# Will this change to a Trainium2 kernel pass its check?

The kernel runs 3 model parts in a row (ditl, mixerb, mamba370) on the 8 cores of one Trainium2 chip. It is written with Tile and Bass and kept as a source tree under src/, which a build step joins into one file. The check builds it, runs it in the instruction-level simulator with the race detector on, and compares the outputs with a reference. The source before the change passes.

## The change

~~~diff
--- a/src/common/exchange.py
+++ b/src/common/exchange.py
@@ -1,14 +1,15 @@
-ARRIVED = 16
-ROWS = "R (S a) i c -> S (R a) i c"
-TILE = "R (S a) c -> S (R a) c"
+ARRIVED = LEFT = 16
+ROWS = "R (S a) c -> S (R a) c"
 SPREAD = "R (m a) c -> S (R a) m c"
 SLOTS = "R p m -> S p R m"
-def scatter_rows(k, out, src, arrival):
-    k.pool.remote_dma_broadcast_einops(out, src, remote_sem=arrival, local_sem=k.sent, rearrange=ROWS)
-def scatter_tile(k, out, src, arrival):
-    k.pool.remote_dma_broadcast_einops(out, src, remote_sem=arrival, local_sem=k.sent, rearrange=TILE)
-def spread_rows(k, out, src, arrival):
-    k.pool.remote_dma_broadcast_einops(out, src, remote_sem=arrival, local_sem=k.sent, repeat=SPREAD, sizes={"a": 16})
-def gather_slots(k, out, src, arrival):
-    k.pool.remote_dma_broadcast_einops(out, src, remote_sem=arrival, local_sem=k.sent, repeat=SLOTS)
+def send(k, c, out, src, name, **pattern):
+    local = getattr(k.L, name, None)
+    c.sent += 16 * (local is None)
+    k.pool.remote_dma_broadcast_einops(out, src, remote_sem=getattr(k.X, name), local_sem=local or k.sent, **pattern)
+def scatter_tile(k, c, out, src, name):
+    send(k, c, out, src, name, rearrange=ROWS)
+def spread_rows(k, c, out, src, name):
+    send(k, c, out, src, name, repeat=SPREAD, sizes={"a": 16})
+def gather_slots(k, c, out, src, name):
+    send(k, c, out, src, name, repeat=SLOTS)
 
--- a/src/common/kit.py
+++ b/src/common/kit.py
@@ -3,15 +3,16 @@
 F32, BF16 = mybir.dt.float32, mybir.dt.bfloat16
 ALU, ACT, AX = mybir.AluOpType, mybir.ActivationFunctionType, mybir.AxisListType
 HALVES = (1, 0)
-def open_kit(tc, ins, t, banks, arrivals):
+def open_kit(tc, ins, t, banks, arrivals, gates):
     nc = tc.nc
     k = SimpleNamespace(tc=tc, nc=nc, ins=ins, t=t, banks=banks, pe=nc.tensor, act=nc.scalar, dve=nc.vector, pool=nc.gpsimd, sp=nc.sync)
     for n in ("PE", "ACT", "DVE", "POOL"):
         setattr(k, n, tc.alloc_semaphore("count_" + n.lower()))
     k.X = SimpleNamespace(**{n: tc.alloc_semaphore("x_" + n, fresh=True) for n in arrivals})
+    k.L = SimpleNamespace(**{n: tc.alloc_semaphore("l_" + n) for n in gates})
     return k
 def start_counts(k):
-    return SimpleNamespace(pe=0, act=0, dve=0, pool=0, bank=[(k.PE, 0)] * 8, rs=[0] * 8)
+    return SimpleNamespace(pe=0, act=0, dve=0, pool=0, sent=0, bank=[(k.PE, 0)] * 8, rs=[0] * 8)
 def f32(k, b, n=512, p=128):
     return k.banks[:p, b, :n]
 def bf16(k, b, n=1024, p=128):
--- a/src/ditl/attention.py
+++ b/src/ditl/attention.py
@@ -14,7 +14,7 @@
         p.matmul(f32(k, u), lhsT=t.qT[hs, q0:q0 + 128], rhs=t.kT[hs, :], start=True, stop=True).then_inc(k.PE, 1)
     c.pe += 4
     c.scores = c.pe - 3
-def weigh(k, c, half, between=None):
+def weigh(k, c, half, behind):
     t, p, v, p0, a0, d0 = k.t, k.pe, k.dve, c.pe, c.act, c.dve
     g = lambda n: getattr(t, n + str(half))
     mx, sm, rc, mix, pr, pT = *(g(n) for n in ("mx", "sm", "rc", "mix")), t.pr, t.pT
@@ -25,7 +25,7 @@
         k.act.wait_ge(k.DVE, d0 + M_AT[u])
         k.act.activation(pr[:, u, :], f32(k, u), ACT.Exp, bias=mx[:, u:u + 1], accum_out=sm[:, u:u + 1]).then_inc(k.ACT, 1)
     def transposed(u):
-        p.wait_ge(k.ACT, a0 + e_at[u])
+        p.wait_ge(k.ACT, a0 + 1 + u)
         p.wait_ge(*(c.bank[T_BANK[u]] if u < 2 else (k.DVE, d0 + C_AT[u - 2])))
         for kt in range(4):
             mm = p.transpose(bf16(k, T_BANK[u % 2])[:, kt * 128:kt * 128 + 128], pr[:, u, kt * 128:kt * 128 + 128], t.id[:])
@@ -34,7 +34,7 @@
         v.wait_ge(k.PE, p0 + T_AT[u])
         if u >= 2:
             v.wait_ge(k.PE, p0 + A_AT[u - 2])
-        v.tensor_copy(pT[:, u % 2].rearrange("p t c -> p (t c)"), bf16(k, T_BANK[u % 2], 512)).then_inc(k.DVE, 1)
+        v.tensor_copy(pT[:, 0, u % 2].rearrange("p t c -> p (t c)"), bf16(k, T_BANK[u % 2], 512)).then_inc(k.DVE, 1)
     def result(u):
         if u == 0:
             p.wait_ge(k.ACT, c.val)
@@ -44,82 +44,73 @@
             p.wait_ge(k.DVE, d0 + X_AT[0])
         hs = slice(u % 2 * 64, u % 2 * 64 + 64)
         for kt in range(4):
-            mm = p.matmul(f32(k, 6)[:, u * 64:u * 64 + 64], lhsT=pT[:, u % 2, kt, :], rhs=t.val[:, kt, hs], start=kt == 0, stop=kt == 3)
+            mm = p.matmul(f32(k, 6)[:, u * 64:u * 64 + 64], lhsT=pT[:, 0, u % 2, kt, :], rhs=t.val[:, kt, hs], start=kt == 0, stop=kt == 3)
         mm.then_inc(k.PE, 1)
     def normalized(i):
         s = slice(2 * i, 2 * i + 2)
-        v.wait_ge(k.ACT, a0 + e_at[2 * i + 1])
+        v.wait_ge(k.ACT, a0 + 2 * i + 2)
         v.reciprocal(rc[:, s], sm[:, s]).then_inc(k.DVE, 1)
         v.wait_ge(k.DVE, d0 + X_AT[i] - 1)
         v.wait_ge(k.PE, p0 + A_AT[2 * i + 1])
         v.tensor_tensor(mix[:, i, :].rearrange("p (h e) -> p h e", h=2), f32(k, 6)[:, i * 128:i * 128 + 128].rearrange("p (h e) -> p h e", h=2),
                         rc[:, s].unsqueeze(2).to_broadcast([128, 2, 64]), ALU.mult).then_inc(k.DVE, 1)
         k.pool.wait_ge(k.DVE, d0 + X_AT[i])
-        exchange.scatter_tile(k, g("mixR")[:, i, :], mix[:, i, :], getattr(k.X, f"mix{half}{'ab'[i]}"))
-    extra = int(between is not None)
-    e_at = (1, 2, 3 + extra, 4 + extra)
-    exponential(0), exponential(1)
-    if between:
-        c.act = a0 + 2
-        between(k, c)
-    exponential(2), exponential(3)
+        exchange.scatter_tile(k, c, g("mixR")[:, i, :], mix[:, i, :], f"mix{half}{'ab'[i]}")
+    for u in range(4):
+        exponential(u)
+    c.act = a0 + 4
+    behind(k, c)
     maximum(0), maximum(1), maximum(2), copied(0), maximum(3), copied(1), normalized(0), copied(2), copied(3), normalized(1)
     transposed(0), transposed(1), result(0), transposed(2), result(1), transposed(3), result(2), result(3)
-    c.pe, c.act, c.dve = p0 + 8, a0 + 4 + extra, d0 + 12
-    c.bank[0:4] = [(k.ACT, a0 + e_at[u]) for u in range(4)]
+    c.pe, c.dve = p0 + 8, d0 + 12
+    c.bank[0:4] = [(k.ACT, a0 + 1 + u) for u in range(4)]
     c.bank[4], c.bank[7], c.bank[6] = (k.DVE, d0 + C_AT[2]), (k.DVE, d0 + C_AT[3]), (k.DVE, d0 + 12)
-def heads(i):
-    return [(n, 2 * i + n, slice(64 * n, 64 * n + 64)) for n in range(2)]
-def tile_scores(k, c, half, i):
-    t, p, v, p0, a0, d0 = k.t, k.pe, k.dve, c.pe, c.act, c.dve
+def prepare(k, c, half):
+    t, p, v, a0, d0 = k.t, k.pe, k.dve, c.act, c.dve
     mx, sm = getattr(t, f"mx{half}"), getattr(t, f"sm{half}")
-    p.wait_ge(k.DVE, c.qT)
-    q0 = half * 256 + i * 128
-    for n, u, hs in heads(i):
-        p.wait_ge(*c.bank[n])
-        p.matmul(f32(k, n), lhsT=t.qT[hs, q0:q0 + 128], rhs=t.kT[hs, :], start=True, stop=True).then_inc(k.PE, 1)
-        v.wait_ge(k.PE, p0 + 1 + n)
-        v.tensor_reduce(mx[:, u:u + 1], f32(k, n), AX.X, ALU.max, negate=True).then_inc(k.DVE, 1)
-        k.act.wait_ge(k.DVE, d0 + 1 + n)
-        k.act.activation(t.pr[:, u, :], f32(k, n), ACT.Exp, bias=mx[:, u:u + 1], accum_out=sm[:, u:u + 1]).then_inc(k.ACT, 1)
-        c.bank[n] = (k.ACT, a0 + 1 + n)
-    c.pe, c.act, c.dve = p0 + 2, a0 + 2, d0 + 2
-    c.tile_e = a0 + 1
-def tile_transposes(k, c, i):
-    for n, u, _ in heads(i):
-        k.pe.wait_ge(k.ACT, c.tile_e + n)
-        k.pe.wait_ge(*c.bank[T_BANK[n]])
-        for kt in range(4):
-            mm = k.pe.transpose(bf16(k, T_BANK[n])[:, kt * 128:kt * 128 + 128], k.t.pr[:, u, kt * 128:kt * 128 + 128], k.t.id[:])
+    scores(k, c, half)
+    for u in range(4):
+        v.wait_ge(k.PE, c.scores + u)
+        v.tensor_reduce(mx[:, u:u + 1], f32(k, u), AX.X, ALU.max, negate=True).then_inc(k.DVE, 1)
+        k.act.wait_ge(k.DVE, d0 + 1 + u)
+        k.act.activation(t.pr[:, u, :], f32(k, u), ACT.Exp, bias=mx[:, u:u + 1], accum_out=sm[:, u:u + 1]).then_inc(k.ACT, 1)
+        c.bank[u] = (k.ACT, a0 + 1 + u)
+    c.act, c.dve = a0 + 4, d0 + 4
+    c.early = (a0 + 1, c.pe + 1)
+def transposes(k, c):
+    p = k.pe
+    for b in range(2):
+        p.wait_ge(*c.bank[T_BANK[b]])
+        for u in (2 * b, 2 * b + 1):
+            p.wait_ge(k.ACT, c.early[0] + u)
+            for kt in range(4):
+                mm = p.transpose(bf16(k, T_BANK[b])[:, (u % 2) * 512 + kt * 128:(u % 2) * 512 + kt * 128 + 128], k.t.pr[:, u, kt * 128:kt * 128 + 128], k.t.id[:])
         mm.then_inc(k.PE, 1)
-    c.tile_t = c.pe + 1
+    c.early = (c.early[0], c.pe + 1)
     c.pe += 2
-def tile_copies(k, c):
-    for n in range(2):
-        k.dve.wait_ge(k.PE, c.tile_t + n)
-        k.dve.tensor_copy(k.t.pT[:, n].rearrange("p t c -> p (t c)"), bf16(k, T_BANK[n], 512)).then_inc(k.DVE, 1)
-        c.bank[T_BANK[n]] = (k.DVE, c.dve + 1 + n)
-    c.tile_c = c.dve + 1
-    c.dve += 2
-def tile_results(k, c, half, i):
-    t, p, v, d0 = k.t, k.pe, k.dve, c.dve
+def results(k, c, half):
+    t, p, v, p0, d0 = k.t, k.pe, k.dve, c.pe, c.dve
     g = lambda n: getattr(t, n + str(half))
-    s = slice(2 * i, 2 * i + 2)
+    for i in range(2):
+        v.wait_ge(k.PE, c.early[1] + i)
+        v.tensor_copy(t.pT[:, i].rearrange("p u t c -> p (u t c)"), bf16(k, T_BANK[i])).then_inc(k.DVE, 1)
+        v.reciprocal(g("rc")[:, 2 * i:2 * i + 2], g("sm")[:, 2 * i:2 * i + 2]).then_inc(k.DVE, 1)
+        c.bank[T_BANK[i]] = (k.DVE, d0 + 2 * i + 1)
     p.wait_ge(*c.bank[6])
-    for n, u, hs in heads(i):
-        p.wait_ge(k.DVE, c.tile_c + n)
-        for kt in range(4):
-            mm = p.matmul(f32(k, 6)[:, n * 64:n * 64 + 64], lhsT=t.pT[:, n, kt, :], rhs=t.val[:, kt, hs], start=kt == 0, stop=kt == 3)
+    for i in range(2):
+        p.wait_ge(k.DVE, d0 + 2 * i + 1)
+        for u in range(2):
+            hs = slice(64 * u, 64 * u + 64)
+            for kt in range(4):
+                mm = p.matmul(f32(k, 6)[:, i * 128 + u * 64:i * 128 + u * 64 + 64], lhsT=t.pT[:, i, u, kt, :], rhs=t.val[:, kt, hs], start=kt == 0, stop=kt == 3)
         mm.then_inc(k.PE, 1)
-    c.pe += 2
-    v.wait_ge(k.ACT, c.tile_e + 1)
-    v.reciprocal(g("rc")[:, s], g("sm")[:, s]).then_inc(k.DVE, 1)
-    v.wait_ge(k.DVE, d0 + 1)
-    v.wait_ge(k.PE, c.pe)
-    v.tensor_tensor(g("mix")[:, i, :].rearrange("p (h e) -> p h e", h=2), f32(k, 6)[:, 0:128].rearrange("p (h e) -> p h e", h=2),
-                    g("rc")[:, s].unsqueeze(2).to_broadcast([128, 2, 64]), ALU.mult).then_inc(k.DVE, 1)
-    c.dve = d0 + 2
+    v.wait_ge(k.DVE, d0 + 4)
+    v.wait_ge(k.PE, p0 + 2)
+    for i in range(2):
+        v.tensor_tensor(g("mix")[:, i, :].rearrange("p (h e) -> p h e", h=2), f32(k, 6)[:, i * 128:i * 128 + 128].rearrange("p (h e) -> p h e", h=2),
+                        g("rc")[:, 2 * i:2 * i + 2].unsqueeze(2).to_broadcast([128, 2, 64]), ALU.mult).then_inc(k.DVE, 1)
+        k.pool.wait_ge(k.DVE, d0 + 5 + i)
+        exchange.scatter_tile(k, c, g("mixR")[:, i, :], g("mix")[:, i, :], f"mix{half}{'ab'[i]}")
+    c.pe, c.dve = p0 + 2, d0 + 6
     c.bank[6] = (k.DVE, c.dve)
-    k.pool.wait_ge(k.DVE, c.dve)
-    exchange.scatter_tile(k, g("mixR")[:, i, :], g("mix")[:, i, :], getattr(k.X, f"mix{half}{'ab'[i]}"))
 
--- a/src/ditl/config.py
+++ b/src/ditl/config.py
@@ -4,7 +4,7 @@
 COND, BMA = 0, 8
 BQ, BK, BUP, BO, BDN, BMB = 0, 1, 2, 6, 14, 22
 GATE1, SHIFT2, SCALE2, GATE2 = 0, 8, 16, 24
-L_COND, L_X, L_WMA, L_WK, L_WQ, L_VB, L_PICK, L_WV, L_WMB, L_WO, L_WUP, L_WDN = 0, (1, 2, 4, 5), 3, 6, 7, 8, 9, 10, 11, 12, 13, 14
+L_COND, L_X, L_WMA, L_WK, L_WQ, L_VB, L_PICK, L_WV, L_WMB, L_WO, L_WUP, L_WDN = 0, (1, 2, 3, 4), 5, 6, 7, 8, 9, 10, 11, 12, 13, 14
 ON_ACT = 3
 END = 15
 def rows(src, n=None):
@@ -20,9 +20,9 @@
         [(t.vrowA[0:8, :], rows(g("cond")[0, :]))],
         x[0],
         x[1],
-        [(t.wmA[:], wm[:, :, bass.ds(pid * 256, 256)]), (t.vrowA2[:], rows(g("b_mod")[bass.ds(pid * 256, 256)]))],
         x[2],
         x[3],
+        [(t.wmA[:], wm[:, :, bass.ds(pid * 256, 256)]), (t.vrowA2[:], rows(g("b_mod")[bass.ds(pid * 256, 256)]))],
         [(t.wk[:], chunks(g("w_k")))],
         [(t.wq[:], chunks(g("w_q")))],
         vec + [(t.bv[:], rows(g("b_v")))],
--- a/src/ditl/finish.py
+++ b/src/ditl/finish.py
@@ -19,5 +19,5 @@
     c.bank[bank] = (k.DVE, d0 + 1)
 def send(k, c, half):
     k.pool.wait_ge(k.DVE, c.y0)
-    exchange.spread_rows(k, getattr(k.t, f"y0f{half}")[:], getattr(k.t, f"y0{half}")[:], getattr(k.X, f"y0{half}"))
+    exchange.spread_rows(k, c, getattr(k.t, f"y0f{half}")[:], getattr(k.t, f"y0{half}")[:], f"y0{half}")
 
--- a/src/ditl/mlp.py
+++ b/src/ditl/mlp.py
@@ -39,5 +39,5 @@
     c.bank[banks[0]], c.bank[banks[1]] = (k.ACT, c.act), (k.DVE, c.dve)
     k.pool.wait_ge(k.ACT, c.act)
     k.pool.wait_ge(k.DVE, c.dve)
-    exchange.scatter_tile(k, g("recv")[:, i, :], g("part")[:, i, :], getattr(k.X, f"rs{half}{'ab'[i]}"))
+    exchange.scatter_tile(k, c, g("recv")[:, i, :], g("part")[:, i, :], f"rs{half}{'ab'[i]}")
 
--- a/src/ditl/modulation.py
+++ b/src/ditl/modulation.py
@@ -37,14 +37,14 @@
             mm = k.pe.matmul(f32(k, bank)[:, m:m + 1], lhsT=w[:, kk, m * 128:m * 128 + 128], rhs=k.t.sc[:, kk:kk + 1], start=kk == 0, stop=kk == 7)
     mm.then_inc(k.PE, 1)
     c.pe += 1
-def send(k, c, mine, every, bias, bank, at, arrival):
+def send(k, c, mine, every, bias, bank, at, name):
     n = mine.shape[1]
     k.dve.wait_ge(k.PE, at)
     k.dve.tensor_tensor(mine[:], f32(k, bank, n), bias, ALU.add).then_inc(k.DVE, 1)
     c.dve += 1
     c.bank[bank] = (k.DVE, c.dve)
     k.pool.wait_ge(k.DVE, c.dve)
-    exchange.gather_slots(k, every[:], mine[:], arrival)
+    exchange.gather_slots(k, c, every[:], mine[:], name)
 GATE1, GATE1_BIAS, SCALE2, SHIFT2, GATE2, GATE2_BIAS = range(6)
 def gathered(k, c):
     t, v, d0 = k.t, k.dve, c.dve
--- a/src/ditl/norm2.py
+++ b/src/ditl/norm2.py
@@ -19,5 +19,5 @@
     c.act += 1
     c.bank[bt] = (k.ACT, c.act)
     k.pool.wait_ge(k.ACT, c.act)
-    exchange.gather_slots(k, g("h2")[:], g("h2T")[:].rearrange("p j s -> p (j s)"), getattr(k.X, f"h2{half}"))
+    exchange.gather_slots(k, c, g("h2")[:], g("h2T")[:].rearrange("p j s -> p (j s)"), f"h2{half}")
 
--- a/src/ditl/plan.py
+++ b/src/ditl/plan.py
@@ -11,7 +11,7 @@
     ("g1", [128, 8], F32), ("st", [128, 4, 2, 6], F32), ("mv", [128, 4, 2], F32), ("ve", [128, 4], F32), ("rs", [128, 4], F32),
     ("mcols", [128, 6, 8], F32), ("mhl", [128, 2, 6, 8], BF16), ("mrows", [128, 6, 256], F32), ("pick", [128, 48], BF16),
     ("qT", [128, 512], BF16), ("kT", [128, 512], BF16), ("val", [128, 4, 128], BF16),
-    ("pr", [128, 4, 512], BF16), ("pT", [128, 2, 4, 128], BF16),
+    ("pr", [128, 4, 512], BF16), ("pT", [128, 2, 2, 4, 128], BF16),
 ]
 def of_half(h):
     return [(n + str(h), s, d) for n, s, d in (
--- a/src/main.py
+++ b/src/main.py
@@ -21,7 +21,7 @@
 def tile_stack_ditl_mixerb_mamba370_kernel(tc, ins, outs):
     nc = tc.nc
     with arena.open_arena(nc, schedule.REGIONS) as (t, banks):
-        k = kit.open_kit(tc, ins, t, banks, schedule.ARRIVALS)
+        k = kit.open_kit(tc, ins, t, banks, schedule.ARRIVALS, schedule.GATES)
         k.ld, k.sent, k.end = stream.open_ring(k), tc.alloc_semaphore("sent"), tc.alloc_semaphore("end")
         done = {}
         with tc.tile_critical(name="layers", done=done):
--- a/src/mamba370/out.py
+++ b/src/mamba370/out.py
@@ -17,7 +17,7 @@
         k.dve.tensor_copy(t.bpart[:, i, 512:1024], f32(k, banks[2 * i + 1])).then_inc(k.DVE, 1)
         k.pool.wait_ge(k.ACT, a0 + 1 + i)
         k.pool.wait_ge(k.DVE, d0 + 1 + i)
-        exchange.scatter_tile(k, t.brecv[:, i, :], t.bpart[:, i, :], getattr(k.X, "b" + "ab"[i]))
+        exchange.scatter_tile(k, c, t.brecv[:, i, :], t.bpart[:, i, :], "b" + "ab"[i])
         c.bank[banks[2 * i]], c.bank[banks[2 * i + 1]] = (k.ACT, a0 + 1 + i), (k.DVE, d0 + 1 + i)
     c.pe, c.act, c.dve = p0 + 4, a0 + 2, d0 + 2
 def residual(k, c, x):
@@ -52,5 +52,5 @@
     c.dve = d0 + 4
     c.bank[bank], c.bank[bank2] = (k.DVE, d0 + 4), (k.DVE, d0 + 1)
     k.pool.wait_ge(k.DVE, c.dve)
-    exchange.spread_rows(k, t.y2f[:], t.y2[:], k.X.y2)
+    exchange.spread_rows(k, c, t.y2f[:], t.y2[:], "y2")
 
--- a/src/mamba370/rms.py
+++ b/src/mamba370/rms.py
@@ -24,7 +24,7 @@
     c.pe, c.act, c.dve, c.pool = p0 + 2, a0 + 1, d0 + 3, c.pool + 1
     c.bank[bs], c.bank[bt] = (k.DVE, d0 + 1), (k.DVE, d0 + 3)
     k.pool.wait_ge(k.DVE, c.dve)
-    exchange.gather_slots(k, t.xT[:], t.yxs[:], k.X.xT)
+    exchange.gather_slots(k, c, t.xT[:], t.yxs[:], "xT")
 def chunk(k, kk):
     x = k.t.xT[:].rearrange("p r (f q i a) -> p q f i r a", f=2, q=3, i=2)
     return x[:, kk // 2, kk % 2]
--- a/src/mixerb/channel_mlp.py
+++ b/src/mixerb/channel_mlp.py
@@ -39,7 +39,7 @@
         k.dve.tensor_copy(t.cpart[:, i, 512:768], f32(k, FIRST[i] + 1, 256)).then_inc(k.DVE, 1)
         k.pool.wait_ge(k.ACT, a0 + ROWS_AT[i])
         k.pool.wait_ge(k.DVE, d0 + 2 + i)
-        exchange.scatter_tile(k, t.crecv[:, i, :], t.cpart[:, i, :], getattr(k.X, f"c{b}{'ab'[i]}"))
+        exchange.scatter_tile(k, c, t.crecv[:, i, :], t.cpart[:, i, :], f"c{b}{'ab'[i]}")
         c.bank[FIRST[i]], c.bank[FIRST[i] + 1] = (k.ACT, a0 + ROWS_AT[i]), (k.DVE, d0 + 2 + i)
     wait(k, p, cfg.l_down(b))
     p.wait_ge(k.DVE, c.wcu[b])
@@ -68,5 +68,5 @@
     c.bank[bank] = (k.DVE, c.dve)
 def send(k, c, b, out):
     k.pool.wait_ge(k.DVE, c.xn)
-    exchange.spread_rows(k, out[:], getattr(k.t, f"xn{b}")[:], getattr(k.X, f"xn{b}"))
+    exchange.spread_rows(k, c, out[:], getattr(k.t, f"xn{b}")[:], f"xn{b}")
 
--- a/src/mixerb/token_norm.py
+++ b/src/mixerb/token_norm.py
@@ -7,5 +7,5 @@
     k.dve.wait_ge(k.ACT, c.tgb)
     ownernorm.scaled(k, c, x, g("trs")[:], t.tgb[:, 2 * b, :], t.tgb[:, 2 * b + 1, :], t.tmid[:], t.th[:], bank)
     k.pool.wait_ge(k.DVE, c.dve)
-    exchange.spread_rows(k, t.hA[:], t.th[:], getattr(k.X, f"th{b}"))
+    exchange.spread_rows(k, c, t.hA[:], t.th[:], f"th{b}")
 
--- a/src/schedule.py
+++ b/src/schedule.py
@@ -1,6 +1,6 @@
 from src.common import setup, stream, warm
 from src.common.arena import end_of
-from src.common.exchange import ARRIVED
+from src.common.exchange import ARRIVED, LEFT
 from src.common.kit import ALU, start_counts
 from src.ditl import attention, config as dcfg, finish, mlp, modulation as mod, norm1, norm2, oproj, plan as dplan, qkv
 from src.mamba370 import config as bcfg, conv, decay, fold as bfold, gate, link, mix, out as bout, plan as bplan, rms
@@ -17,34 +17,35 @@
 REGIONS = [RA, RL, RT, R0, R1, RM, R2, R3, RB]
 ARRIVALS = ["modA", "modB", "mix1a", "mix1b", "mix0a", "mix0b", "h21", "h20", "rs1a", "rs1b", "rs0a", "rs0b", "y01", "y00",
             "th0", "th1", "c0a", "c0b", "c1a", "c1b", "xn0", "xn1", "xT", "ba", "bb", "y2"]
+GATES = ["modA", "mix1b", "h21", "th0"]
 def emit(k):
     c = start_counts(k)
     c.wcu = [0, 0]
     t = k.t
+    static = dcfg.loads(k, 0)
+    k.at = stream.table([len(b) for b in static + mcfg.loads(k) + bcfg.loads(k, 0)])
+    stream.issue(k, k.act, static, 0, dcfg.ON_ACT)
+    stream.issue(k, k.sp, static, dcfg.ON_ACT, dcfg.L_WMA)
     pid = k.sp.partition_id()
     bundles = dcfg.loads(k, pid) + mcfg.loads(k) + bcfg.loads(k, pid)
-    k.at = stream.table([len(b) for b in bundles])
-    load = lambda a, b: stream.issue(k, k.sp, bundles, a, b)
-    stream.issue(k, k.act, bundles, 0, dcfg.ON_ACT)
-    load(dcfg.ON_ACT, dcfg.L_PICK)
+    def load(first, last, behind):
+        k.sp.wait_ge(getattr(k.L, behind), LEFT)
+        stream.issue(k, k.sp, bundles, first, last)
+    stream.issue(k, k.sp, bundles, dcfg.L_WMA, dcfg.L_PICK)
     ditl_front(k, c)
     k.sp.wait_ge(k.DVE, c.ident)
-    k.sp.wait_ge(k.X.modA, ARRIVED)
-    load(dcfg.L_PICK, dcfg.L_WUP)
-    k.sp.wait_ge(k.X.mix1b, ARRIVED)
-    load(dcfg.L_WUP, dcfg.END)
-    k.sp.wait_ge(k.X.h21, ARRIVED)
+    load(dcfg.L_PICK, dcfg.L_WUP, "modA")
+    load(dcfg.L_WUP, dcfg.END, "mix1b")
+    ditl_back(k, c)
     k.sp.wait_ge(k.PE, c.mod_read)
-    load(mcfg.FIRST, mcfg.l_down(0))
-    k.sp.wait_ge(k.X.th0, ARRIVED)
-    load(mcfg.l_down(0), len(bundles))
-    ditl_back(k, c)
+    load(mcfg.FIRST, mcfg.l_down(0), "h21")
     x = mixer(k, c)
+    load(mcfg.l_down(0), len(bundles), "th0")
     mamba(k, c, x)
     e = k.pool
     for n in ("y01", "y00", "xn1", "y2"):
         e.wait_ge(getattr(k.X, n), ARRIVED)
-    e.wait_ge(k.sent, 16 * len(ARRIVALS))
+    e.wait_ge(k.sent, c.sent)
     e.wait_ge(k.DVE, c.dve)
     e.wait_ge(k.ACT, c.act)
     e.wait_ge(k.PE, c.pe)
@@ -66,7 +67,7 @@
     at = c.pe
     mod.columns(k, c, dcfg.L_WMA, t.vrowA2[:], t.vcolA[:, 8:10], 5)
     k.dve.wait_ge(k.DVE, c.dve)
-    mod.send(k, c, t.mineA, t.mA, t.vcolA[:, dcfg.BMA:dcfg.BMA + 2], 4, at, k.X.modA)
+    mod.send(k, c, t.mineA, t.mA, t.vcolA[:, dcfg.BMA:dcfg.BMA + 2], 4, at, "modA")
     norm1.scale(k, c, 0, g - 1, ALU.add)
     warm.spin(k, c, 2, 7)
     norm1.scale(k, c, 1, g)
@@ -84,7 +85,7 @@
     c.mod_read = c.pe
     mod.columns(k, c, dcfg.L_WMB, t.vrowB2[:], t.vcolB[:, 22:26], 5)
     k.dve.wait_ge(k.DVE, c.dve)
-    mod.send(k, c, t.mineB, t.mB, t.vcolB[:, dcfg.BMB:dcfg.BMB + 4], 7, c.mod_read, k.X.modB)
+    mod.send(k, c, t.mineB, t.mB, t.vcolB[:, dcfg.BMB:dcfg.BMB + 4], 7, c.mod_read, "modB")
     attention.scores(k, c, 1)
     qkv.values(k, c)
     attention.weigh(k, c, 1, qkv.copy_values)
@@ -92,33 +93,28 @@
     bfold.constants(k, c)
     oproj.own_rows(k, c, 1, 3)
     own = c.pe
+    qkv.queries(k, c)
     mod.gathered(k, c)
-    qkv.queries(k, c)
     mod.along_rows(k, c, mod.GATE1, 2)
     rows1 = (k.ACT, c.act)
     oproj.prepare(k, c, 1, 3, own, rows1)
     mod.along_rows(k, c, mod.SCALE2, 5)
-    attention.tile_scores(k, c, 0, 0)
     warm.spin(k, c, 3, 7)
     oproj.emit(k, c, 1, 5, 3)
-    attention.tile_transposes(k, c, 0)
     norm2.statistics(k, c, 1, 2)
     norm2.emit(k, c, 1, 2, 5)
-    attention.tile_copies(k, c)
-    oproj.own_rows(k, c, 0, 3)
-    oproj.prepare(k, c, 0, 3, c.pe, rows1)
-    mod.along_rows(k, c, mod.GATE2, 2)
+    attention.prepare(k, c, 0)
+    oproj.own_rows(k, c, 0, 5)
+    oproj.prepare(k, c, 0, 5, c.pe, rows1)
+    mod.along_rows(k, c, mod.GATE2, 6)
     c.rows2 = (k.ACT, c.act)
-    attention.tile_results(k, c, 0, 0)
-    attention.tile_scores(k, c, 0, 1)
     finish.prepare(k, c, 1)
-    warm.spin(k, c, 6, 5)
+    attention.transposes(k, c)
+    warm.spin(k, c, 2, 5)
     mlp.up(k, c, 1, (2, 3))
     hid = c.hid
-    attention.tile_transposes(k, c, 1)
-    attention.tile_copies(k, c)
+    attention.results(k, c, 0)
     mlp.down(k, c, 1, 0, hid, (0, 1))
-    attention.tile_results(k, c, 0, 1)
     mlp.down(k, c, 1, 1, hid, (4, 5))
     mfold.columns(k, c, 6)
     mfold.token_rows(k, c, 0, 2)
~~~

## Review

The change moves the local semaphores of four sends to new gate semaphores, reorders loads and rewrites the attention of half 0. In what order does src/schedule.py emit loads and stages, and which regions and arrival names does it set?

~~~text
$ cat -n src/schedule.py | sed -n '1,80p'
1	from src.common import setup, stream, warm
2	from src.common.arena import end_of
3	from src.common.exchange import ARRIVED
4	from src.common.kit import ALU, start_counts
5	from src.ditl import attention, config as dcfg, finish, mlp, modulation as mod, norm1, norm2, oproj, plan as dplan, qkv
6	from src.mamba370 import config as bcfg, conv, decay, fold as bfold, gate, link, mix, out as bout, plan as bplan, rms
7	from src.mixerb import channel_mlp, channel_norm, config as mcfg, fold as mfold, plan as mplan, token_mix, token_norm
8	RA = (0, dplan.MODULATION)
9	RL = (0, bplan.LATE)
10	RT = (6144, mplan.ROWS)
11	R0 = (end_of(RA), setup.REGION + dplan.WEIGHTS + dplan.SMALL)
12	R1 = (end_of(R0), dplan.EARLY)
13	RM = (end_of(R0), mplan.ACTS)
14	R2 = (max(end_of(R1), end_of(RM)), dplan.of_half(1) + dplan.of_half(0))
15	R3 = (end_of(R2), dplan.RESULT + mplan.WEIGHTS + bplan.WEIGHTS)
16	RB = (R2[0], bplan.ACTS)
17	REGIONS = [RA, RL, RT, R0, R1, RM, R2, R3, RB]
18	ARRIVALS = ["modA", "modB", "mix1a", "mix1b", "mix0a", "mix0b", "h21", "h20", "rs1a", "rs1b", "rs0a", "rs0b", "y01", "y00",
19	            "th0", "th1", "c0a", "c0b", "c1a", "c1b", "xn0", "xn1", "xT", "ba", "bb", "y2"]
20	def emit(k):
21	    c = start_counts(k)
22	    c.wcu = [0, 0]
23	    t = k.t
24	    pid = k.sp.partition_id()
25	    bundles = dcfg.loads(k, pid) + mcfg.loads(k) + bcfg.loads(k, pid)
26	    k.at = stream.table([len(b) for b in bundles])
27	    load = lambda a, b: stream.issue(k, k.sp, bundles, a, b)
28	    stream.issue(k, k.act, bundles, 0, dcfg.ON_ACT)
29	    load(dcfg.ON_ACT, dcfg.L_PICK)
30	    ditl_front(k, c)
31	    k.sp.wait_ge(k.DVE, c.ident)
32	    k.sp.wait_ge(k.X.modA, ARRIVED)
33	    load(dcfg.L_PICK, dcfg.L_WUP)
34	    k.sp.wait_ge(k.X.mix1b, ARRIVED)
35	    load(dcfg.L_WUP, dcfg.END)
36	    k.sp.wait_ge(k.X.h21, ARRIVED)
37	    k.sp.wait_ge(k.PE, c.mod_read)
38	    load(mcfg.FIRST, mcfg.l_down(0))
39	    k.sp.wait_ge(k.X.th0, ARRIVED)
40	    load(mcfg.l_down(0), len(bundles))
41	    ditl_back(k, c)
42	    x = mixer(k, c)
43	    mamba(k, c, x)
44	    e = k.pool
45	    for n in ("y01", "y00", "xn1", "y2"):
46	        e.wait_ge(getattr(k.X, n), ARRIVED)
47	    e.wait_ge(k.sent, 16 * len(ARRIVALS))
48	    e.wait_ge(k.DVE, c.dve)
49	    e.wait_ge(k.ACT, c.act)
50	    e.wait_ge(k.PE, c.pe)
51	    e.nop().then_inc(k.end, 1)
52	    stored = {"y0f1": "y01", "y0f0": "y00", "y1f": "xn1", "y2f": "y2"}
53	    done = {(getattr(k.X, x), ARRIVED): [getattr(t, n)[:]] for n, x in stored.items()}
54	    done[(k.end, 1)] = [getattr(t, n)[:] for n in vars(t) if n not in stored] + [k.banks[:]]
55	    return done
56	def ditl_front(k, c):
57	    t = k.t
58	    setup.first(k, c)
59	    setup.rest(k, c)
60	    mod.silu_cond(k, c)
61	    norm1.stats_on_act(k, c, 0)
62	    norm1.stats(k, c, 1)
63	    g = c.pool
64	    norm1.stats(k, c, 2)
65	    mod.product(k, c, t.wmA, 2, dcfg.L_WMA, 4)
66	    at = c.pe
67	    mod.columns(k, c, dcfg.L_WMA, t.vrowA2[:], t.vcolA[:, 8:10], 5)
68	    k.dve.wait_ge(k.DVE, c.dve)
69	    mod.send(k, c, t.mineA, t.mA, t.vcolA[:, dcfg.BMA:dcfg.BMA + 2], 4, at, k.X.modA)
70	    norm1.scale(k, c, 0, g - 1, ALU.add)
71	    warm.spin(k, c, 2, 7)
72	    norm1.scale(k, c, 1, g)
73	    warm.spin(k, c, 2, 7)
74	    norm1.stats(k, c, 3)
75	    norm1.scale(k, c, 2, g + 1)
76	    warm.spin(k, c, 3, 7)
77	    norm1.scale(k, c, 3, g + 2)
78	    mod.columns(k, c, dcfg.L_VB, t.vrowB[:], t.vcolB[:, 0:22], 5)
79	    c.vcolB = c.dve
80	    warm.spin(k, c, 2, 7)
~~~

Lines 1 to 80 show SP gates on arrivals of modA, mix1b, h21 and th0, which the change swaps for local counts. Hazards: loads landing on memory still in use, pT growth, static loads, banks, semaphore counts. The arrival gates and region starts are in src/schedule.py lines 8 to 40; tile lists are named in plan files. How does src/ditl/plan.py size and order its tiles?

~~~text
$ grep -rnE . src/ditl/plan.py
1:from src.common.kit import BF16, F32
2:MODULATION = [("wmA", [128, 8, 256], BF16), ("wmB", [128, 8, 512], BF16)]
3:WEIGHTS = [
4:    ("wq", [128, 8, 128], BF16), ("wk", [128, 8, 128], BF16),
5:    ("wv", [128, 8, 128], BF16), ("wo", [128, 8, 1024], BF16), ("wup", [128, 8, 512], BF16), ("wdn", [128, 4, 1024], BF16),
6:]
7:EARLY = [("x", [128, 4, 1024], BF16), ("xh", [128, 4, 1024], BF16), ("hT", [128, 8, 512], BF16)]
8:SMALL = [
9:    ("vrowA", [8, 128], BF16), ("vrowA2", [2, 128], BF16), ("vrowB", [22, 128], BF16), ("vrowB2", [4, 128], BF16), ("bv", [1, 128], BF16), ("vcolA", [128, 10], F32), ("vcolB", [128, 26], F32),
10:    ("sg", [128, 8], F32), ("sc", [128, 8], BF16), ("mineA", [128, 2], F32), ("mA", [128, 8, 2], F32), ("mineB", [128, 4], F32), ("mB", [128, 8, 4], F32),
11:    ("g1", [128, 8], F32), ("st", [128, 4, 2, 6], F32), ("mv", [128, 4, 2], F32), ("ve", [128, 4], F32), ("rs", [128, 4], F32),
12:    ("mcols", [128, 6, 8], F32), ("mhl", [128, 2, 6, 8], BF16), ("mrows", [128, 6, 256], F32), ("pick", [128, 48], BF16),
13:    ("qT", [128, 512], BF16), ("kT", [128, 512], BF16), ("val", [128, 4, 128], BF16),
14:    ("pr", [128, 4, 512], BF16), ("pT", [128, 2, 4, 128], BF16),
15:]
16:def of_half(h):
17:    return [(n + str(h), s, d) for n, s, d in (
18:        ("mx", [128, 4], F32), ("sm", [128, 4], F32), ("rc", [128, 4], F32), ("mix", [128, 2, 128], BF16), ("mixR", [128, 2, 128], BF16),
19:        ("mixT", [128, 8, 32], BF16), ("xb", [128, 256], F32), ("x1", [128, 256], F32), ("xb2", [128, 256], F32), ("nss", [128, 3], F32), ("nsq", [128, 256], BF16),
20:        ("nvar", [128, 1], F32), ("nrs", [128, 1], F32), ("h2c", [128, 256], F32), ("h2n", [128, 256], BF16), ("h2T", [128, 8, 32], BF16),
21:        ("h2", [128, 8, 256], BF16), ("hid", [128, 4, 2, 128], BF16), ("part", [128, 2, 1024], BF16), ("recv", [128, 2, 1024], BF16),
22:        ("x2", [128, 256], F32), ("y0", [128, 256], BF16), ("yss", [128, 3], F32))]
23:RESULT = [("y0f1", [128, 8, 256], BF16), ("y0f0", [128, 8, 256], BF16)]
~~~

The region starts in src/schedule.py lines 8 to 16 depend on end_of and the arena. How does src/common/arena.py place the tiles of a region, and does it check overlap or the limit of memory?

~~~text
$ cat -n src/common/arena.py | sed -n '1,28p'
1	from contextlib import contextmanager
2	from types import SimpleNamespace
3	from concourse import mybir
4	from src.common.kit import F32
5	ORIGIN, LIMIT = 16512, 229344
6	SIZE = {"float32": 4, "bfloat16": 2}
7	def width(shape, dtype):
8	    n = SIZE[str(dtype).split(".")[-1]]
9	    for d in shape[1:]:
10	        n *= d
11	    return -(-n // 32) * 32
12	def end_of(region):
13	    base, items = region
14	    return base + sum(width(s, d) for _, s, d in items)
15	def lay(nc, t, region):
16	    at, items = region
17	    for name, shape, dtype in items:
18	        assert not hasattr(t, name), name
19	        assert ORIGIN + at + width(shape, dtype) <= LIMIT, name
20	        setattr(t, name, nc.alloc_sbuf_tensor_at(name, list(shape), dtype, offset=ORIGIN + at))
21	        at += width(shape, dtype)
22	@contextmanager
23	def open_arena(nc, regions):
24	    with nc.sbuf_tensor("arena", [128, LIMIT - ORIGIN - 64], mybir.dt.uint8) as _, nc.psum_tensor("banks", [128, 8, 512], F32) as banks:
25	        t = SimpleNamespace()
26	        for r in regions:
27	            lay(nc, t, r)
28	        yield t, banks
~~~

The change issues static loads with partition 0 and renumbers the bundles. Does any bundle below L_WMA in src/ditl/config.py use pid, and which tiles does each bundle fill?

~~~text
$ cat -n src/ditl/config.py | sed -n '1,35p'
1	import concourse.bass as bass
2	EPS = 1e-6
3	TILES = (2, 3, 0, 1)
4	COND, BMA = 0, 8
5	BQ, BK, BUP, BO, BDN, BMB = 0, 1, 2, 6, 14, 22
6	GATE1, SHIFT2, SCALE2, GATE2 = 0, 8, 16, 24
7	L_COND, L_X, L_WMA, L_WK, L_WQ, L_VB, L_PICK, L_WV, L_WMB, L_WO, L_WUP, L_WDN = 0, (1, 2, 4, 5), 3, 6, 7, 8, 9, 10, 11, 12, 13, 14
8	ON_ACT = 3
9	END = 15
10	def rows(src, n=None):
11	    return src.rearrange("(n p) -> n p", p=128)
12	def chunks(src):
13	    return src.rearrange("(k p) c -> p k c", p=128)
14	def loads(k, pid):
15	    t, g = k.t, lambda n: k.ins["ditl_" + n]
16	    wm = chunks(g("w_mod"))
17	    x = [[(t.x[:, tt, :], g("x")[tt * 128:tt * 128 + 128, :])] for tt in TILES]
18	    vec = [(t.vrowB[at:at + n, :], rows(g(name))) for at, n, name in ((BQ, 1, "b_q"), (BK, 1, "b_k"), (BUP, 4, "b_up"), (BO, 8, "b_o"), (BDN, 8, "b_down"))]
19	    return [
20	        [(t.vrowA[0:8, :], rows(g("cond")[0, :]))],
21	        x[0],
22	        x[1],
23	        [(t.wmA[:], wm[:, :, bass.ds(pid * 256, 256)]), (t.vrowA2[:], rows(g("b_mod")[bass.ds(pid * 256, 256)]))],
24	        x[2],
25	        x[3],
26	        [(t.wk[:], chunks(g("w_k")))],
27	        [(t.wq[:], chunks(g("w_q")))],
28	        vec + [(t.bv[:], rows(g("b_v")))],
29	        [(t.pick[:, 16:32], t.id[:, bass.ds(pid * 16, 16)])],
30	        [(t.wv[:], chunks(g("w_v")))],
31	        [(t.wmB[:], wm[:, :, bass.ds(pid * 512 + 2048, 512)]), (t.vrowB2[:], rows(g("b_mod")[bass.ds(pid * 512 + 2048, 512)]))],
32	        [(t.wo[:], chunks(g("w_o")))],
33	        [(t.wup[:], chunks(g("w_up")))],
34	        [(t.wdn[:], chunks(g("w_down")))],
35	    ]
~~~

src/ditl/config.py shows cond and all four x bundles without pid, which answers the static load question for bundles below L_WMA. R3, RB and RL hold mamba tiles per src/schedule.py lines 9, 15 and 16. Which tiles and sizes does src/mamba370/plan.py list?

~~~text
$ grep -rnE . src/mamba370/plan.py
1:from src.common.kit import BF16, F32
2:from src.mamba370.config import WIDTH
3:WEIGHTS = [
4:    ("vrowS", [26, 128], BF16), ("vcolS", [128, 26], F32), ("wb", [128, 8, WIDTH], BF16),
5:    ("hb", [128, 3, 4], BF16), ("hbf", [128, 2, 4], F32), ("na", [128, 4], F32), ("skf", [128, 2], F32), ("dsk", [128, 2, 128], BF16),
6:    ("tri", [128, 256], BF16), ("uT", [128, 4, 260], BF16),
7:]
8:LATE = [("wo2", [128, 2, 1024], BF16), ("diag", [128, 4, 4, 128], BF16)]
9:ARRIVING = [("xT", [128, 8, 192], BF16), ("brecv", [128, 2, 1026], BF16), ("y2f", [128, 8, 256], BF16)]
10:ACTS = ARRIVING + [
11:    ("ysq1", [96, 256], BF16), ("yms", [96, 1], F32), ("yrs", [96, 1], F32), ("yxh", [96, 256], BF16), ("yxs", [128, 192], BF16),
12:    ("dT", [4, 256], F32), ("dz", [128, 2, 4], F32), ("da", [128, 2, 4], F32), ("dt", [128, 2, 4], F32), ("dth", [128, 2, 4], F32), ("aa", [128, 2, 4], F32),
13:    ("ahi", [128, 2, 4], BF16), ("alo", [128, 2, 4], BF16), ("nrun", [128, 2, 4], F32), ("D", [128, 4, 384], BF16), ("sg2", [128, 2, 256], F32),
14:    ("sT", [128, 4, 256], BF16), ("Gm", [128, 384], BF16), ("link", [128, 4, 384], BF16), ("vdt", [128, 2, 4, 64], BF16), ("gz", [128, 2, 256], BF16),
15:    ("yT", [128, 2, 256], BF16), ("ysq", [128, 2, 256], BF16), ("bpart", [128, 2, 1026], BF16), ("yr", [128, 256], BF16),
16:    ("bs2", [128, 4], F32), ("bro", [128, 1], F32), ("y2", [128, 256], BF16),
17:]
~~~

RT, RM and R3 hold mixer tiles per src/schedule.py lines 10, 13 and 15. Which tiles and sizes does src/mixerb/plan.py list?

~~~text
$ grep -rnE . src/mixerb/plan.py
1:from src.common.kit import BF16, F32
2:def of_block(b):
3:    return [(n + str(b), s, d) for n, s, d in (
4:        ("wtu", [128, 2, 384], BF16), ("wtd", [128, 3, 256], BF16), ("wcu", [128, 6, 384], BF16), ("wcd", [128, 3, 768], BF16),
5:        ("bcd", [1, 768], BF16), ("bcb", [128, 6], BF16), ("bupf", [128, 3], F32),
6:        ("tvar", [96, 1], F32), ("trs", [96, 1], F32), ("cst", [128, 2, 3, 6], F32),
7:        ("cmv", [128, 2, 2], F32), ("cve", [128, 2], F32), ("crs", [128, 2], F32), ("xn", [96, 256], BF16), ("xss", [96, 3], F32))]
8:WEIGHTS = of_block(0) + of_block(1) + [("vrowM", [40, 128], BF16), ("vcolM", [128, 40], F32), ("tgb", [96, 4, 256], BF16)]
9:ROWS = [("trow", [1, 4, 768], BF16)]
10:ACTS = [
11:    ("tsq", [96, 256], BF16), ("tmid", [96, 256], F32), ("th", [96, 256], BF16), ("hA", [128, 6, 256], BF16), ("xA", [128, 6, 256], BF16), ("tg", [128, 3, 768], BF16), ("x1b", [128, 2, 768], BF16),
12:    ("cxh", [128, 2, 768], BF16), ("chT", [128, 6, 2, 128], BF16), ("chid", [128, 2, 3, 128], BF16), ("cpart", [128, 2, 768], BF16), ("crecv", [128, 2, 768], BF16),
13:    ("y1f", [128, 6, 256], BF16),
14:]
~~~

The bundles after l_down(0) run to the end of the mamba list. Which tiles do the bundles of src/mamba370/config.py fill, and where do they use pid?

~~~text
$ grep -rnE . src/mamba370/config.py
1:import concourse.bass as bass
2:from src.ditl.config import chunks, rows
3:from src.mixerb import config as before
4:EPS = 1e-5
5:VAL, PUT, GET = (0, 1), 2, 3
6:ZCOL, DTCOL, WIDTH = 512, 768, 772
7:GA, GO, TAP = 0, 8, 10
8:L_VEC, L_W, L_WO = before.END, before.END + 1, before.END + 2
9:def loads(k, pid):
10:    t, g = k.t, lambda n: k.ins["mamba370_" + n]
11:    vec = [(t.vrowS[GA:GA + 8, :], rows(g("g_a"))), (t.vrowS[GO:GO + 2, :], rows(g("g_o")))]
12:    taps = g("taps")
13:    vec.append((t.vrowS[TAP:TAP + 8, :], taps[:, bass.ds(pid * 256, 256)].rearrange("j (n p) -> j n p", p=128)))
14:    vec.append((t.vrowS[TAP + 8:TAP + 16, :], taps[:, 2048:2304].rearrange("j (n p) -> j n p", p=128)))
15:    for n, name in enumerate(("dt_bias", "a_log", "skip")):
16:        vec.append((t.hb[:, n, :], g(name)[0:4].unsqueeze(0).to_broadcast([128, 4])))
17:    u = chunks(g("w_u"))
18:    return [
19:        vec,
20:        [(t.wb[:, :, 0:256], u[:, :, bass.ds(pid * 256, 256)]), (t.wb[:, :, 256:512], u[:, :, 2048:2304]),
21:         (t.wb[:, :, ZCOL:ZCOL + 256], chunks(g("w_z"))), (t.wb[:, :, DTCOL:WIDTH], chunks(g("w_dt")))],
22:        [(t.wo2[:], chunks(g("w_o")))],
23:    ]
~~~

Setup tiles open R0 per src/schedule.py line 11 and the ident count gates the loads after ditl_front. Which tiles does src/common/setup.py hold, and how is c.ident set?

~~~text
$ cat -n src/common/setup.py | sed -n '1,43p'
1	from src.common.kit import ALU, AX, BF16, F32
2	REGION = [
3	    ("one", [128, 128], F32), ("id32", [128, 128], F32), ("id", [128, 128], BF16), ("i8", [128, 128], BF16),
4	    ("ones", [128, 128], BF16), ("sel", [128, 48], BF16), ("fold32", [128, 32], F32),
5	    ("blk3", [128, 3, 32], F32), ("blk4", [128, 4, 32], F32), ("blkr", [128, 3, 32], F32), ("mhalf", [128, 4], F32),
6	    ("zero", [128, 128], F32), ("mask32", [128, 128], F32), ("mask", [128, 128], BF16), ("junk", [128, 4], F32), ("epsr", [1, 132], F32),
7	]
8	def first(k, c):
9	    t, g, v, p0, d0 = k.t, k.pool, k.dve, c.pool, c.dve
10	    g.memset(t.one[:], 1.0).then_inc(k.POOL, 1)
11	    g.wait_ge(k.POOL, p0 + 1)
12	    g.affine_select(t.id32[:], t.one[:], [[-1, 128]], ALU.is_equal, 0.0, base=0, channel_multiplier=1).then_inc(k.POOL, 1)
13	    g.memset(t.mhalf[:], -0.5).then_inc(k.POOL, 1)
14	    g.memset(t.zero[:], 0.0).then_inc(k.POOL, 1)
15	    g.wait_ge(k.POOL, p0 + 4)
16	    g.tensor_tensor(t.junk[:], t.one[:, :4], t.mhalf[:], ALU.pow).then_inc(k.POOL, 1)
17	    g.affine_select(t.mask32[:], t.zero[:], [[1, 128]], ALU.is_ge, -32768.0, base=0, channel_multiplier=-1).then_inc(k.POOL, 1)
18	    c.pool = c.masked32 = p0 + 6
19	    v.memset(t.ones[:], 1.0).then_inc(k.DVE, 1)
20	    v.wait_ge(k.POOL, p0 + 2)
21	    v.tensor_copy(t.id[:], t.id32[:]).then_inc(k.DVE, 1)
22	    c.dve = c.ident = d0 + 2
23	def rest(k, c):
24	    t, v, d0 = k.t, k.dve, c.dve
25	    v.memset(t.sel[:], 0.0).then_inc(k.DVE, 1)
26	    v.tensor_reduce(t.fold32[:], t.id32[:].rearrange("p (q b) -> p b q", b=32), AX.X, ALU.add).then_inc(k.DVE, 1)
27	    v.tensor_scalar(t.i8[:], t.id32[:], 0.125, None, ALU.mult).then_inc(k.DVE, 1)
28	    v.memset(t.epsr[:, 0:128], 1.0).then_inc(k.DVE, 1)
29	    for n, value in enumerate((0.0, 1e-6, 0.0)):
30	        v.memset(t.epsr[:, 128 + n:129 + n], value).then_inc(k.DVE, 1)
31	    v.wait_ge(k.DVE, d0 + 2)
32	    v.tensor_tensor(t.sel[:, 16:32], t.fold32[:, 0:16], t.fold32[:, 16:32], ALU.add).then_inc(k.DVE, 1)
33	    rows = t.fold32[:].unsqueeze(1)
34	    v.tensor_scalar(t.blk3[:], rows.to_broadcast([128, 3, 32]), 1.0 / 768, None, ALU.mult).then_inc(k.DVE, 1)
35	    v.tensor_scalar(t.blk4[:], rows.to_broadcast([128, 4, 32]), 1.0 / 1024, None, ALU.mult).then_inc(k.DVE, 1)
36	    v.tensor_scalar(t.blkr[:], rows.to_broadcast([128, 3, 32]), 1.0 / 1024, None, ALU.mult).then_inc(k.DVE, 1)
37	    v.wait_ge(k.DVE, d0 + 11)
38	    v.tensor_scalar(t.blkr[0:32], t.blkr[0:32], 2.0, None, ALU.mult).then_inc(k.DVE, 1)
39	    v.wait_ge(k.POOL, c.masked32)
40	    v.tensor_copy(t.mask[:], t.mask32[:]).then_inc(k.DVE, 1)
41	    c.dve = c.consts = d0 + 13
42	    v.memset(t.pick[:], 0.0).then_inc(k.DVE, 1)
43	    c.dve = c.blank = c.dve + 1
~~~

src/common/setup.py line 22 sets c.ident and lines 42 to 43 blank pick. The plans give the map: R0 ends at 74336 before and 76384 after pT grows by 2048, and R3 ends at 211808, under the limit 229344 - 16512 = 212832. The arena asserts each tile against LIMIT in src/common/arena.py line 19, and pT fits. Which counts and banks does src/ditl/attention.py use?

~~~text
$ cat -n src/ditl/attention.py | sed -n '1,62p'
1	from src.common import exchange
2	from src.common.kit import ACT, ALU, AX, bf16, f32
3	T_AT, A_AT = (1, 2, 4, 6), (3, 5, 7, 8)
4	M_AT, C_AT, X_AT = (1, 2, 3, 5), (4, 6, 9, 10), (8, 12)
5	T_BANK = (4, 7)
6	def scores(k, c, half):
7	    t, p = k.t, k.pe
8	    p.wait_ge(k.ACT, c.kT)
9	    p.wait_ge(k.DVE, c.qT)
10	    for u in range(4):
11	        i, hs = u // 2, slice(u % 2 * 64, u % 2 * 64 + 64)
12	        q0 = half * 256 + i * 128
13	        p.wait_ge(*c.bank[u])
14	        p.matmul(f32(k, u), lhsT=t.qT[hs, q0:q0 + 128], rhs=t.kT[hs, :], start=True, stop=True).then_inc(k.PE, 1)
15	    c.pe += 4
16	    c.scores = c.pe - 3
17	def weigh(k, c, half, between=None):
18	    t, p, v, p0, a0, d0 = k.t, k.pe, k.dve, c.pe, c.act, c.dve
19	    g = lambda n: getattr(t, n + str(half))
20	    mx, sm, rc, mix, pr, pT = *(g(n) for n in ("mx", "sm", "rc", "mix")), t.pr, t.pT
21	    def maximum(u):
22	        v.wait_ge(k.PE, c.scores + u)
23	        v.tensor_reduce(mx[:, u:u + 1], f32(k, u), AX.X, ALU.max, negate=True).then_inc(k.DVE, 1)
24	    def exponential(u):
25	        k.act.wait_ge(k.DVE, d0 + M_AT[u])
26	        k.act.activation(pr[:, u, :], f32(k, u), ACT.Exp, bias=mx[:, u:u + 1], accum_out=sm[:, u:u + 1]).then_inc(k.ACT, 1)
27	    def transposed(u):
28	        p.wait_ge(k.ACT, a0 + e_at[u])
29	        p.wait_ge(*(c.bank[T_BANK[u]] if u < 2 else (k.DVE, d0 + C_AT[u - 2])))
30	        for kt in range(4):
31	            mm = p.transpose(bf16(k, T_BANK[u % 2])[:, kt * 128:kt * 128 + 128], pr[:, u, kt * 128:kt * 128 + 128], t.id[:])
32	        mm.then_inc(k.PE, 1)
33	    def copied(u):
34	        v.wait_ge(k.PE, p0 + T_AT[u])
35	        if u >= 2:
36	            v.wait_ge(k.PE, p0 + A_AT[u - 2])
37	        v.tensor_copy(pT[:, u % 2].rearrange("p t c -> p (t c)"), bf16(k, T_BANK[u % 2], 512)).then_inc(k.DVE, 1)
38	    def result(u):
39	        if u == 0:
40	            p.wait_ge(k.ACT, c.val)
41	            p.wait_ge(*c.bank[6])
42	        p.wait_ge(k.DVE, d0 + C_AT[u])
43	        if u == 2:
44	            p.wait_ge(k.DVE, d0 + X_AT[0])
45	        hs = slice(u % 2 * 64, u % 2 * 64 + 64)
46	        for kt in range(4):
47	            mm = p.matmul(f32(k, 6)[:, u * 64:u * 64 + 64], lhsT=pT[:, u % 2, kt, :], rhs=t.val[:, kt, hs], start=kt == 0, stop=kt == 3)
48	        mm.then_inc(k.PE, 1)
49	    def normalized(i):
50	        s = slice(2 * i, 2 * i + 2)
51	        v.wait_ge(k.ACT, a0 + e_at[2 * i + 1])
52	        v.reciprocal(rc[:, s], sm[:, s]).then_inc(k.DVE, 1)
53	        v.wait_ge(k.DVE, d0 + X_AT[i] - 1)
54	        v.wait_ge(k.PE, p0 + A_AT[2 * i + 1])
55	        v.tensor_tensor(mix[:, i, :].rearrange("p (h e) -> p h e", h=2), f32(k, 6)[:, i * 128:i * 128 + 128].rearrange("p (h e) -> p h e", h=2),
56	                        rc[:, s].unsqueeze(2).to_broadcast([128, 2, 64]), ALU.mult).then_inc(k.DVE, 1)
57	        k.pool.wait_ge(k.DVE, d0 + X_AT[i])
58	        exchange.scatter_tile(k, g("mixR")[:, i, :], mix[:, i, :], getattr(k.X, f"mix{half}{'ab'[i]}"))
59	    extra = int(between is not None)
60	    e_at = (1, 2, 3 + extra, 4 + extra)
61	    exponential(0), exponential(1)
62	    if between:
~~~

weigh now runs behind after all four exponentials; results waits on bank 6, d0 + 2i + 1 and p0 + 2. The meaning of the local semaphore is open. Which lines of lib/concourse define remote_dma_broadcast_einops, local_sem, alloc_semaphore, ds and partition_id?

~~~text
$ grep -rnE 'def remote_dma_broadcast|local_sem|def alloc_semaphore|def ds\(|def partition_id|fresh' lib/concourse
(library or docs, not printed)
~~~

The lib grep pointed to open_sends.py lines 2 and 654. Which condition leads to the message at line 654?

~~~text
$ cat -n lib/concourse/open_sends.py | sed -n '596,672p'
(library or docs, not printed)
~~~

The four gated sends have an SP wait alone. What does src/main.py place after the critical section named layers, and does anything there send again or reset the rings?

~~~text
$ cat -n src/main.py | sed -n '1,32p'
1	from src import schedule
2	from src.common import arena, kit, stream
3	from src.common.exchange import ARRIVED
4	C8 = ("core_a", "core_b", "hbm")
5	def input_shard_spec():
6	    cols, rows, vec = (None, C8), (C8, None), (C8,)
7	    spec = {}
8	    for n in ("q", "k", "v"):
9	        spec["ditl_w_" + n], spec["ditl_b_" + n] = cols, vec
10	    spec |= {"ditl_w_up": cols, "ditl_b_up": vec, "ditl_w_down": rows}
11	    for b in "01":
12	        spec |= {f"mixerb_w_c{b}up": cols, f"mixerb_b_c{b}up": vec, f"mixerb_w_c{b}down": rows}
13	    spec |= {"mamba370_w_z": cols, "mamba370_dt_bias": vec, "mamba370_a_log": vec, "mamba370_skip": vec,
14	             "mamba370_w_dt": cols, "mamba370_g_o": vec, "mamba370_w_o": rows}
15	    return spec
16	def store(nc, dst, full):
17	    dst = dst.rearrange("(i p) (q c) -> p q i c", p=128, c=256)
18	    src = full[:].rearrange("p (q i) c -> p q i c", i=2)
19	    for i in range(2):
20	        nc.sync.dma_start(out=dst[:, :, i, :], in_=src[:, :, i, :])
21	def tile_stack_ditl_mixerb_mamba370_kernel(tc, ins, outs):
22	    nc = tc.nc
23	    with arena.open_arena(nc, schedule.REGIONS) as (t, banks):
24	        k = kit.open_kit(tc, ins, t, banks, schedule.ARRIVALS)
25	        k.ld, k.sent, k.end = stream.open_ring(k), tc.alloc_semaphore("sent"), tc.alloc_semaphore("end")
26	        done = {}
27	        with tc.tile_critical(name="layers", done=done):
28	            done.update(schedule.emit(k))
29	        store(nc, outs[0][256:512, :], t.y0f1)
30	        store(nc, outs[0][0:256, :], t.y0f0)
31	        store(nc, outs[1], t.y1f)
32	        store(nc, outs[2], t.y2f)
~~~

src/main.py lines 29 to 32 issue stores on nc.sync behind the critical section, with no send or reset written there. bass.ds and the truth value of the semaphore handle are left open.

## Verdict

1. The change gates SP loads on their own sends, merges half 0's attention, doubles pT and issues two x loads early.
2. Memory: pT adds 2048 bytes. R0 ends at 76384 and R3 at 211808, below 229344 - 16512 = 212832 (arena.py line 19).
3. Loads: X arrivals ordered them before. trow overlays wmB and wo2 overlays wmA; SP still waits for PE at mod_read. The pick load follows ident and, through the modA send's DVE wait, the memset. L_X and L_WMA are renumbered with the bundles.
4. Counts: each gate has one send of 16; c.sent counts the others.
5. Banks: prepare takes 0 to 3 through c.bank; transposes fills 4 and 7 after the DVE copies; results waits for bank 6, for d0 + 2i + 1 and for p0 + 2.
6. Tiles: pr is rewritten after the scores, which PE issues behind half 1's transposes. pT is copied after later PE counts. val was waited for in weigh.
7. The risk that weighs most is a ring reset without a GpSimd wait (open_sends.py line 653). main.py shows no later send; the reset condition stays open. It likely does not fire, so the kernel likely passes.

Forecast: passes.

## The check

~~~text
tile_stack_ditl_mixerb_mamba370.py: 37 modules, 1625 lines
Relative error of output 0 in the simulator: 2.310e-03
Relative error of output 1 in the simulator: 5.220e-03
Relative error of output 2 in the simulator: 6.862e-03
1 passed
~~~

## What the pass rests on

The check passed with three errors below 7e-03, which agrees with the verdict but names no guard. The pick bundle is first in ring slot 9, so the modA gate may be its one order behind the memset. Where over src/ are pick, blank and L_PICK used?

~~~text
$ grep -rnE 't\.pick|c\.blank|L_PICK|setup\.rest|c\.ident' src
src/ditl/config.py:7:L_COND, L_X, L_WMA, L_WK, L_WQ, L_VB, L_PICK, L_WV, L_WMB, L_WO, L_WUP, L_WDN = 0, (1, 2, 3, 4), 5, 6, 7, 8, 9, 10, 11, 12, 13, 14
src/ditl/config.py:29:        [(t.pick[:, 16:32], t.id[:, bass.ds(pid * 16, 16)])],
src/ditl/modulation.py:8:    k.pe.wait_ge(k.DVE, c.ident)
src/ditl/oproj.py:8:    wait(k, p, cfg.L_PICK)
src/ditl/oproj.py:9:    p.wait_ge(k.DVE, c.blank)
src/ditl/oproj.py:15:            mm = p.matmul(k.banks[32 * q:32 * q + 32, bank, :256], lhsT=t.pick[:, 16 - 16 * i:48 - 16 * i], rhs=t.x[:, 2 * half + i, q * 256:q * 256 + 256], start=i == 0, stop=i == 1)
src/schedule.py:34:    stream.issue(k, k.sp, bundles, dcfg.L_WMA, dcfg.L_PICK)
src/schedule.py:36:    k.sp.wait_ge(k.DVE, c.ident)
src/schedule.py:37:    load(dcfg.L_PICK, dcfg.L_WUP, "modA")
src/schedule.py:60:    setup.rest(k, c)
src/common/warm.py:4:    k.pe.wait_ge(k.DVE, c.ident)
src/common/setup.py:22:    c.dve = c.ident = d0 + 2
src/common/setup.py:42:    v.memset(t.pick[:], 0.0).then_inc(k.DVE, 1)
src/common/setup.py:43:    c.dve = c.blank = c.dve + 1
~~~

src/schedule.py lines 36 and 37 and setup.py lines 22, 42 and 43 show that SP waits for ident, set before the pick memset, and then for the modA gate. Own_rows waits for both writes but does not order them. Does the kernel fail once the pick load alone is issued ahead of the gate?

The modA gate on SP, now the local semaphore of the core's own send, orders the pick load behind the DVE memset of pick: Pool waits for a later DVE count before that send. The wait for c.ident is met before the memset, and bundle 9 is the first of ring slot 9, so it has no ring wait. With the pick load alone issued ahead of the gate, the DMA write of pick[:, 16:32] and the memset of all of pick are unordered, and the race detector should report a data race.

~~~diff
--- a/src/schedule.py
+++ b/src/schedule.py
@@ -34,7 +34,8 @@
     stream.issue(k, k.sp, bundles, dcfg.L_WMA, dcfg.L_PICK)
     ditl_front(k, c)
     k.sp.wait_ge(k.DVE, c.ident)
-    load(dcfg.L_PICK, dcfg.L_WUP, "modA")
+    stream.issue(k, k.sp, bundles, dcfg.L_PICK, dcfg.L_WV)
+    load(dcfg.L_WV, dcfg.L_WUP, "modA")
     load(dcfg.L_WUP, dcfg.END, "mix1b")
     ditl_back(k, c)
     k.sp.wait_ge(k.PE, c.mod_read)
~~~

The race detector likely stops the run with RaceCondition on pick, between the DVE memset and the SP load.

~~~text
tile_stack_ditl_mixerb_mamba370.py: 37 modules, 1626 lines
E   concourse.bass_interp.WorkerRaceCondition: Worker process crashed during simulation: 1 (exit code 1), 2 (exit code 1), 3 (exit code 1), 4 (exit code 1), 5 (exit code 1), 6 (exit code 1), 7 (exit code 1), 8 (exit code 1)
E   Worker 1 raised bass_rust.RaceCondition: Single-core race (core 0)
E   WRITE(timed_kernel/pick_142) without proper synchronization with prior op WRITE(timed_kernel/pick_142) which is DVE instruction #16, but this WRITE is only synchronized with DVE instructions through #2. The current op is SDMA packets on HWDGE queue of SP (qSPDynamicHW) engines 0,1,2,3,4,5,6,7,8,9,10,11,12,13,14,15 (#12 on engine 0).
E   Prior Instruction I-334 : DVE Memset out=[dt.uint32@timed_kernel/pick_142_set:[[24, 128], [1, 24]]] mode=Const constant=0  update:S[count_dve]++1 layer=timed_kernel
E   Current Instruction I-720 :  SP DMACopy out=[dt.bfloat16@timed_kernel/pick_142_set+16:[[48, 128], [1, 16]]] in=[dt.bfloat16@timed_kernel/id_101_set:R[SP_tmp_2671][[128, 128], [1, 16]]] queue=qSPDynamicHW mode=Copy oob_is_err=True cce_op=AluOpType.bypass single_packet=False ant_dge_precooked=False  update:S[ld9]+=16 layer=timed_kernel
E   Prior WRITE AP: PhysicalAccessPattern(ap=[[24, 128], [1, 24]], offset=0, dtype=dt.uint32, dynamic_ap_info=None, memref='timed_kernel/pick_142', memsetref='timed_kernel/pick_142_set', shape_register=None, bass_ap=None)
E   Current WRITE AP: PhysicalAccessPattern(ap=[[48, 128], [1, 16]], offset=16, dtype=dt.bfloat16, dynamic_ap_info=None, memref='timed_kernel/pick_142', memsetref='timed_kernel/pick_142_set', shape_register=None, bass_ap=None)
E   Shadow view of prior WRITE:44
E   Shadow view of current WRITE:84
E   Prior Instruction Traceback:
E     File "test_sim_stack_ditl_mixerb_mamba370.py", line 1161, in test_tile_stack_ditl_mixerb_mamba370
E       _rtest()
E     File "test_sim_stack_ditl_mixerb_mamba370.py", line 867, in test_tile_stack_ditl_mixerb_mamba370
E       _ret = tile_stack_ditl_mixerb_mamba370_kernel(tc, ins, outs)
E     File "src/main.py:28, in tile_stack_ditl_mixerb_mamba370_kernel
E       done.update(schedule__emit(k))
E     File "src/schedule.py:35, in schedule__emit
E       schedule__ditl_front(k, c)
E     File "src/schedule.py:61, in schedule__ditl_front
E       common_setup__rest(k, c)
E     File "src/common/setup.py:42, in common_setup__rest
E       v.memset(t.pick[:], 0.0).then_inc(k.DVE, 1)
E   Current Instruction Traceback:
E     File "test_sim_stack_ditl_mixerb_mamba370.py", line 1161, in test_tile_stack_ditl_mixerb_mamba370
E       _rtest()
E     File "test_sim_stack_ditl_mixerb_mamba370.py", line 867, in test_tile_stack_ditl_mixerb_mamba370
E       _ret = tile_stack_ditl_mixerb_mamba370_kernel(tc, ins, outs)
E     File "src/main.py:28, in tile_stack_ditl_mixerb_mamba370_kernel
E       done.update(schedule__emit(k))
E     File "src/schedule.py:37, in schedule__emit
E       common_stream__issue(k, k.sp, bundles, ditl_config__L_PICK, ditl_config__L_WV)
E     File "src/common/stream.py:17, in common_stream__issue
E       queue.dma_start(out=dst, in_=src).then_inc(k.ld[slot], 16)
E   caused by RuntimeError: in instruction I-720: OpDebugInfo(OpDebugInfoData { op_name: None, tensorizer_id: None, filename: Some("tile_stack_ditl_mixerb_mamba370.py"), lineno: Some(130), bass_funcname: Some("common_stream__issue"), kernel_name: Some("test_tile_stack_ditl_mixerb_mamba370:timed_kernel"), 
E   (The other workers' errors are in this exception's `raised`, and on stderr.)
1 failed
~~~

## Why

In src/schedule.py the change makes SP wait for l_modA, the local semaphore of the core's own modA send, instead of x_modA, before it loads pick. Pool issues that send behind a DVE count later than c.blank, which setup.rest sets at the memset of pick, so the load still follows the memset. With the pick load alone issued ahead of the gate, the run ended in RaceCondition: the write was synchronized with DVE only through #2, while the memset is #16. The passing run does not isolate the other gates, the banks, the larger pT or the open question of a ring reset. In these runs the pick load held behind a wait on a modA semaphore, and it raced with the memset when the ident wait alone stood before it.

Read before the verdict: src/schedule.py:1-80, src/common/arena.py:1-28, src/ditl/config.py:1-35, src/common/setup.py:1-43, src/ditl/attention.py:1-62, lib/concourse/open_sends.py:596-672, src/main.py:1-32.
